# Will this change to a Trainium2 kernel pass its check?

The kernel runs 3 model parts in a row (jina, sd15, granite350) on the 8 cores of one Trainium2 chip. It is written with Tile and Bass and kept as a source tree under src/, which a build step joins into one file. The check builds it, runs it in the instruction-level simulator with the race detector on, and compares the outputs with a reference. The source before the change passes.

## The change

~~~diff
--- a/src/common/consts.py
+++ b/src/common/consts.py
@@ -10,17 +10,26 @@
     c.eye, c.ones = r.place("eye", [128, 128]), r.place("ones", [128, 128])
     c.ramp = r.place("ramp", [128, 128], F32)
     c.sign = r.place("sign", [128, 1], F32)
+    c.sign_row, c.own_row = r.place("sign_row", [1, 1], F32), r.place("own_row", [1, 4])
     c.eps = {e: r.place(f"eps{e}", [128, 1], F32) for e in (1e-05, 1e-06)}
     c.raw = [r.place(f"vec_raw{i}", [128, 128]) for i in range(2)]
     c.vec = [r.place(f"vec{i}", [128, 128], F32) for i in range(2)]
     return c
 def load_own(k):
-    sign = k.nc.inline_tensor(np.repeat(np.array([[1.0], [-1.0]], np.float32), 128, axis=1), name="sign_table")
-    slope = k.ins["jina_slope"][:].partition_broadcast(128)
+    c = k.const
+    sign = k.nc.inline_tensor(np.array([[1.0], [-1.0]], np.float32), name="sign_table")
     k.stream.load("load_own", [
-        (k.const.sign, k.const.sign[:], sign[bass.ds(k.parity, 1), :].rearrange("a p -> p a")),
-        (k.jina.slope_b, k.jina.slope_b[:], slope),
+        (c.sign_row, c.sign_row[:], sign[bass.ds(k.parity, 1), :]), (c.own_row, c.own_row[:, 0:3], k.ins["jina_slope"][:].unsqueeze(0)),
     ])
+def spread_own(k, bank):
+    c, slope = k.const, k.jina.slope
+    with Section(k, "own", c.sign_row, c.own_row, c.ones, c.sign, slope, bank) as s:
+        d = s.dve(k.dve.tensor_copy(out=c.own_row[:, 3:4], in_=c.sign_row[:]))
+        k.pe.wait_ge(s.DVE, d)
+        n = s.pe(k.pe.matmul(bank[:, 0:4], lhsT=c.ones[0:1, :], rhs=c.own_row[:], start=True, stop=True))
+        k.dve.wait_ge(s.PE, n)
+        s.dve(k.dve.tensor_scalar(out=slope[:], in0=bank[:, 0:3], scalar1=-1.0, scalar2=None, op0=ALU.mult))
+        s.dve(k.dve.tensor_copy(out=c.sign[:], in_=bank[:, 3:4]))
 def make(k):
     c = k.const
     with Section(k, "consts", *c.eps.values()) as s:
--- a/src/granite/load.py
+++ b/src/granite/load.py
@@ -8,8 +8,8 @@
     return w, w[:], k.ins[f"granite350_w_{name}"][:, :].rearrange(TILED, p=128)
 def past_keys(k, half, after):
     k.stream.load("g_load_keys", _past(k, "k", k.granite.past)[2 * half : 2 * half + 2], after=after)
-def past_values(k, after):
-    k.stream.load("g_load_values", _past(k, "v", k.granite.values), after=after)
+def past_values(k, first, last, after):
+    k.stream.load("g_load_values", _past(k, "v", k.granite.values)[first:last], after=after)
 def weights(k, names, after):
     t = k.granite
     tensors = {"q": t.wq, "k": t.wk, "v": t.wv, "o": t.wo, "gate": t.w_gate, "up": t.w_up, "down": t.w_down}
--- a/src/jina/attend.py
+++ b/src/jina/attend.py
@@ -12,9 +12,7 @@
         s.act(k.act.activation(out=t.gap[:, 1, :], in_=t.gap[:, 1, :], func=ACT.Abs, bias=k.const.sign[:]))
 def biases(k):
     t = k.jina
-    with Section(k, "j_bias", t.gap, t.slope, t.slope_b, *t.bias) as s:
-        d = s.dve(k.dve.tensor_scalar(out=t.slope[:], in0=t.slope_b[:], scalar1=-1.0, scalar2=None, op0=ALU.mult))
-        k.dve.wait_ge(s.DVE, d)
+    with Section(k, "j_bias", t.gap, t.slope, *t.bias) as s:
         for c in range(3):
             s.dve(k.dve.tensor_scalar(out=t.bias[c][:], in0=t.gap[:], scalar1=t.slope[:, c : c + 1], scalar2=None, op0=ALU.mult))
 def window(slot):
@@ -25,15 +23,17 @@
         for i, slot in enumerate(p.part.slots) for c in range(3)
     ]
 def scores(k, u, bank):
-    t, b = k.jina, u.b
+    t = k.jina
     rows = slice(64, 128) if u.c == 1 else slice(0, 64)
     q, key = (t.q_c, t.k_c) if u.c == 2 else (t.q_ab, t.k_ab)
-    both = lambda ap: ap.rearrange("p (a j) -> p a j", a=2)
-    with Section(k, "j_scores", q, key, t.bias[u.c], t.s[b], t.low[b]) as s:
+    with Section(k, "j_scores", q, key, bank) as s:
         for lo, hi in ((0, 512), (512, 768)):
             last = k.pe.matmul(bank[:, lo:hi], lhsT=q[rows, 128 * u.slot : 128 * u.slot + 128], rhs=key[rows, lo:hi], start=True, stop=True)
-        n = s.pe(last)
-        k.dve.wait_ge(s.PE, n)
+        s.pe(last)
+def weigh(k, u, bank):
+    t, b = k.jina, u.b
+    both = lambda ap: ap.rearrange("p (a j) -> p a j", a=2)
+    with Section(k, "j_weigh", t.bias[u.c], t.s[b], t.low[b]) as s:
         d = s.dve(k.dve.tensor_tensor_reduce(
             out=both(t.s[b][:]), in0=both(bank[:, 0:768]), in1=t.bias[u.c][:, :, window(u.slot)],
             scale=-1.0, scalar=3.0e38, op0=ALU.add, op1=ALU.min, accum_out=t.low[b][:],
@@ -42,14 +42,16 @@
         k.act.wait_ge(s.DVE, d)
         a = s.act(k.act.activation(out=t.p[b][:], in_=t.s[b][:], func=ACT.Exp, bias=t.low[b][:], scale=-1.0, accum_out=t.sum[b][:]))
         s.out(s.ACT, a, t.p[b], t.sum[b])
+def invert(k, u):
+    t, b, diag = k.jina, u.b, k.jina.diag[u.d]
+    with Section(k, "j_invert", t.sum[b], t.inv[b], diag, k.const.eye) as s:
+        d = s.dve(k.dve.reciprocal(out=t.inv[b][:], in_=t.sum[b][:]))
+        k.dve.wait_ge(s.DVE, d)
+        s.dve(k.dve.tensor_scalar(out=diag[:], in0=k.const.eye[:], scalar1=t.inv[b][:], scalar2=None, op0=ALU.mult))
 def turn(k, u):
     t, b, b4, b5, pt, diag = k.jina, u.b, k.ps.b4, k.ps.b5, k.jina.pt[u.d], k.jina.diag[u.d]
-    with Section(k, "j_turn", pt, t.sum[b], t.inv[b], k.const.eye) as s:
+    with Section(k, "j_turn", pt) as s:
         at = lambda j: slice(128 * j, 128 * j + 128)
-        d = s.dve(k.dve.reciprocal(out=t.inv[b][:], in_=t.sum[b][:]))
-        k.dve.wait_ge(s.DVE, d)
-        d = s.dve(k.dve.tensor_scalar(out=diag[:], in0=k.const.eye[:], scalar1=t.inv[b][:], scalar2=None, op0=ALU.mult))
-        k.pe.wait_ge(s.DVE, d)
         for j in range(4):
             last = mm.turn(k, b4[:, at(j)], t.p[b][:, at(j)], diag[:])
         n = s.pe(last)
--- a/src/jina/load.py
+++ b/src/jina/load.py
@@ -9,7 +9,10 @@
     x = k.ins["jina_x"][:, :].rearrange("(s p two) f -> two s p f", two=2, p=128)
     mine, other = (x[bass.ds(at, 1)][0] for at in (k.parity, k.sp.snap(1 - k.parity)))
     slots = [(t.x[i], t.x[i][:], (mine if i < 3 else other)[i % 3]) for i in range(6)]
-    k.stream.load("j_load_x", [*slots, _weight(k, t.wq, "q"), _weight(k, t.wv, "v")])
+    k.stream.load("j_load_x", slots)
+def others(k):
+    t = k.jina
+    k.stream.load("j_load_wqv", [_weight(k, t.wq, "q"), _weight(k, t.wv, "v")])
 def own(k):
     t, ins = k.jina, k.ins
     loads, at = [], 0
--- a/src/jina/plan.py
+++ b/src/jina/plan.py
@@ -26,7 +26,6 @@
     third = r.place("j_s2", [128, D], F32), r.place("j_p2", [128, D])
     r.used = after
     t.slope = r.place("j_slope", [128, 3], F32)
-    t.slope_b = r.place("j_slope_b", [128, 3])
     t.bias = [r.place(f"j_bias{c}", [128, 2, 640], F32) for c in range(3)]
     t.k_ab, t.k_c = r.place("j_k_ab", [128, D]), r.place("j_k_c", [64, D])
     t.q_ab, t.q_c = r.place("j_q_ab", [128, 384]), r.place("j_q_c", [64, 384])
--- a/src/jina/qkv.py
+++ b/src/jina/qkv.py
@@ -6,6 +6,10 @@
     t = k.jina
     with Section(k, "j_turn_x", *t.x, t.x_t, k.const.eye, k.ps.P0, k.ps.P1) as s:
         _turn(k, s)
+def keys(k):
+    t = k.jina
+    with Section(k, "j_keys", t.x_t, t.wk, k.ps.P0) as s:
+        s.pe(_features(k, k.ps.P0, t.wk, 0, 128, 768))
 def project(k):
     t, ps = k.jina, k.ps
     used = (t.x_t, t.wq, t.wk, t.wv, t.k_ab, t.k_c, t.q_ab, t.q_c, t.v, k.const.vec[0], ps.P0, ps.P1, ps.b4, ps.b5, ps.b6, ps.b7)
@@ -32,8 +36,6 @@
 def _project(k, s):
     t, ps = k.jina, k.ps
     col = lambda name, i, rows: vectors.column(k, name, i, rows)
-    n = s.pe(_features(k, ps.P0, t.wk, 0, 128, 768))
-    k.dve.wait_ge(s.PE, n)
     s.dve(k.dve.tensor_scalar(out=t.k_ab[:], in0=ps.P0[:, 0:768], scalar1=col("jina_b_k", 0, 128), scalar2=None, op0=ALU.add))
     n = s.pe(_features(k, ps.b4, t.wq, 0, 128, 384))
     k.dve.wait_ge(s.PE, n)
--- a/src/schedule.py
+++ b/src/schedule.py
@@ -41,7 +41,7 @@
     warm(k, pair, 3, 512)
 def _begin(k):
     name = lambda layer: [n for n, _ in layer]
-    t = k.jina
+    t, ps = k.jina, k.ps
     j_load.keys(k)
     consts.make(k)
     k.dve.memset(k.sd15.wcq[:, :, 640:688], 0.0)
@@ -52,128 +52,133 @@
     k.parity = k.sp.snap(k.pid & 1)
     j_load.positions(k)
     consts.load_own(k)
+    j_load.others(k)
     vectors.load(k, name(jina.VECTORS)[:3], "act")
     ffn.table(k, ffn.LOGS)
-    warm(k, k.ps.b7, 10)
+    warm(k, ps.b7, 10)
     vectors.load(k, name(jina.VECTORS)[3:], "sp")
+    j_qkv.turn(k)
+    j_qkv.keys(k)
+    consts.spread_own(k, ps.b6)
     j_attend.gaps(k)
-    j_qkv.turn(k)
-    vectors.make(k, 0, k.ps.b7)
+    vectors.make(k, 0, ps.b7)
     vectors.load(k, name(sd15.VECTORS + granite.VECTORS), "act")
     j_load.own(k)
     s_load.memory(k)
     s_load.own(k, None)
     s_load.cross(k, None)
     g_keys.shift_table(k)
+    j_qkv.project(k)
     j_attend.biases(k)
-    j_qkv.project(k)
     g_load.past_keys(k, 0, None)
-    g_load.past_keys(k, 1, None)
 def _jina(k):
     t, ps = k.jina, k.ps
     crit, rest = t.crit, t.rest
-    a, b, c = j_attend.scores, j_attend.turn, j_attend.mix
+    s, x, r, b, c = (lambda i, *bank, f=f: f(k, u[i], *bank) for f in (j_attend.scores, j_attend.weigh, j_attend.invert, j_attend.turn, j_attend.mix))
     u = j_attend.units(crit, 0) + j_attend.units(rest, 3)
-    a(k, u[0], ps.P0), a(k, u[1], ps.P1), warm(k, ps.b6, 3), a(k, u[2], ps.P0), warm(k, ps.b6, 2)
-    b(k, u[0]), warm(k, ps.b6, 1), c(k, u[0]), b(k, u[1]), warm(k, ps.b6, 1), c(k, u[1]), b(k, u[2]), warm(k, ps.b6, 1), c(k, u[2])
+    s(0, ps.P0), s(1, ps.P1), x(0, ps.P0), x(1, ps.P1), s(2, ps.P0), r(0), r(1), b(0), x(2, ps.P0)
+    c(0), b(1), r(2), c(1), b(2), c(2)
     exchange.scatter(k, crit.mix_in[:], crit.mix[:])
     j_mixer.own_rows(k)
-    s_memory.make(k)
-    a(k, u[3], ps.P0), warm(k, ps.P1, 4, 512)
+    s(3, ps.P0), x(3, ps.P0), warm(k, ps.P1, 4, 512)
     j_mixer.project(k, crit)
     _norm(k, j_mixer.job(k, crit, "a"), ps.P1)
     exchange.gather(k, crit.all[:], crit.x1_b[:].rearrange(FLAT))
-    exchange.gather(k, k.sd15.cross[:], k.sd15.pack[:], "side")
     ffn.table(k, ffn.TANH)
     j_mixer.add_bias(k, crit)
-    a(k, u[4], ps.P0), a(k, u[5], ps.P1), b(k, u[3]), c(k, u[3]), b(k, u[4]), c(k, u[4]), a(k, u[6], ps.P0)
+    r(3), b(3), s(4, ps.P0), x(4, ps.P0), c(3), s(5, ps.P1), x(5, ps.P1), s(6, ps.P0), x(6, ps.P0)
     s_load.feed(k, crit.all)
+    g_load.past_keys(k, 1, None)
     banks = (ps.P1[:, 0:512], 0), (ps.P1[:, 512:1024], 1), (ps.b6[:], 2)
     ffn.whole(k, j_mixer.net(k, crit), (ps.P1, ps.b6), banks)
     ffn.table(k, ffn.LOGS)
     exchange.scatter(k, crit.sums[:], crit.all[:])
-    b(k, u[5]), a(k, u[7], ps.P0), c(k, u[5]), b(k, u[6]), c(k, u[6])
+    r(4), r(5), b(4), c(4), b(5), r(6), c(5), b(6), c(6)
     vectors.make(k, 1, ps.b4)
     j_mixer.total(k, crit)
     _norm(k, j_mixer.job(k, crit, "m"), ps.P1)
 def _sd15(k):
     t, ps, rest, crit = k.sd15, k.ps, k.jina.rest, k.jina.crit
     every, sums = t.all[:, :, 0:160], t.sums[:, :, 0:160]
-    a, b, c, u = j_attend.scores, j_attend.turn, j_attend.mix, j_attend.units(rest, 3)
+    u = j_attend.units(rest, 3)[4:]
+    s, x, r, b, c = (lambda i, *bank, f=f: f(k, u[i - 7], *bank) for f in (j_attend.scores, j_attend.weigh, j_attend.invert, j_attend.turn, j_attend.mix))
     net = j_mixer.net(k, rest)
     _norm(k, s_own.first_job(k, crit.y_t), ps.P1)
     exchange.gather(k, every, t.h[:].rearrange(FLAT))
-    b(k, u[4]), c(k, u[4]), a(k, u[5], ps.P0)
+    s(7, ps.P0), x(7, ps.P0), s(8, ps.P0), x(8, ps.P0), r(7), b(7), c(7)
     s_own.residual(k, crit.y_t)
-    rows_out.turn(k, crit.y_t, crit.y, 6, 32, ps.P0)
-    rows_out.send(k, "j_crit", crit.y, 32, 768, k.outs[0][0:256, :])
     s_own.scores(k)
-    b(k, u[5]), c(k, u[5])
+    r(8), b(8), c(8)
+    g_load.weights(k, "q", t.qk)
     exchange.scatter(k, rest.mix_in[:], rest.mix[:], "side")
-    g_load.weights(k, "qkv", t.qk)
     s_own.values(k)
     exchange.scatter(k, sums, every)
+    s_memory.make(k)
+    exchange.gather(k, k.sd15.cross[:], k.sd15.pack[:], "side")
+    rows_out.turn(k, crit.y_t, crit.y, 6, 32, ps.P0)
     j_mixer.project(k, rest)
-    norm.layer(k, j_mixer.job(k, rest, "a"))
-    exchange.gather(k, rest.all[:], rest.x1_b[:].rearrange(FLAT), "side")
-    g_load.weights(k, "o", t.sums)
+    g_load.weights(k, "kvo", t.sums)
     s_cross.total(k)
     _norm(k, s_cross.job(k, "c"), ps.P1)
-    ffn.table(k, ffn.TANH)
+    norm.center(k, j_mixer.job(k, rest, "a"))
     s_cross.add_bias(k, "sd15_b_co")
     s_cross.scores(k)
-    ffn.part_gate(k, net, 0)
+    norm.finish(k, j_mixer.job(k, rest, "a"))
+    exchange.gather(k, rest.all[:], rest.x1_b[:].rearrange(FLAT), "side")
     s_cross.values(k)
-    ffn.part_up(k, net, 0)
-    ffn.table(k, ffn.LOGS)
     s_cross.project(k)
     g_keys.rotation(k)
     _norm(k, s_cross.job(k, "m"), ps.P1)
     exchange.gather(k, every, t.h[:].rearrange(FLAT))
+    rows_out.send(k, "j_crit", crit.y, 32, 768, k.outs[0][0:256, :])
     ffn.table(k, ffn.TANH)
     s_cross.add_bias(k, "sd15_b_down")
     j_mixer.add_bias(k, rest)
-    ffn.part_gate(k, net, 1), ffn.part_up(k, net, 1)
-    g_load.past_values(k, t.all)
+    ffn.part_gate(k, net, 0), ffn.part_up(k, net, 0)
+    g_load.past_values(k, 0, 3, t.all)
     ffn.whole(k, s_feed.net(k), (ps.P1, ps.b6, ps.b7), ((ps.b7[:], 0), (ps.P1[:, 0:512], 0), (ps.P1[:, 512:1024], 1)))
     exchange.scatter(k, sums, every)
-    ffn.part_gate(k, net, 2), ffn.part_up(k, net, 2)
-    ffn.table(k, ffn.LOGS)
-    g_keys.turn(k, 0)
+    ffn.part_gate(k, net, 1), ffn.part_up(k, net, 1)
+    g_load.past_values(k, 3, 4, t.sums)
+    g_load.weights(k, ("gate", "up", "down"), None)
     s_feed.total(k)
 def _granite(k):
     t, ps, rest, crit = k.granite, k.ps, k.jina.rest, k.jina.crit
     every, sums = t.all[:, :, 0:128], t.sums[:, :, 0:128]
     net = j_mixer.net(k, rest)
     g_project.start(k, k.sd15.y_t)
+    ffn.table(k, ffn.LOGS)
     norm.rms(k, g_project.job(k, "a"))
-    g_keys.turn(k, 1), g_keys.turn(k, 2)
-    g_load.weights(k, ("gate", "up", "down"), k.sd15.y_t)
-    rows_out.turn(k, k.sd15.y_t, k.sd15.y, 5, 32, ps.P0)
-    rows_out.send(k, "s", k.sd15.y, 32, 640, k.outs[1][:, :])
+    for i in range(3):
+        g_keys.turn(k, i)
     g_project.project(k)
     for i in range(3, 8):
         g_keys.turn(k, i)
+    ffn.table(k, ffn.TANH)
     g_attend.scores(k)
-    warm(k, ps.P0, 4)
+    ffn.part_gate(k, net, 2)
     g_attend.weights(k)
-    warm(k, ps.P0, 2)
+    ffn.part_up(k, net, 2)
     g_attend.values(k)
-    for m in range(6):
-        ffn.part_down(k, net, m)
-    exchange.scatter(k, rest.sums[:], rest.all[:], "side")
+    rows_out.turn(k, k.sd15.y_t, k.sd15.y, 5, 32, ps.P0)
+    rows_out.send(k, "s", k.sd15.y, 32, 640, k.outs[1][:, :])
+    ffn.table(k, ffn.LOGS)
     g_feed.out_project(k)
     norm.rms(k, g_project.job(k, "m"))
     exchange.gather(k, every, t.h[:].rearrange(FLAT))
     ffn.table(k, ffn.TANH)
+    for m in range(6):
+        ffn.part_down(k, net, m)
     ffn.whole(k, g_feed.net(k), (ps.P1, ps.b6, ps.b7), ((ps.b6[:], 0), (ps.b7[:], 0)))
     exchange.scatter(k, sums, every)
+    exchange.scatter(k, rest.sums[:], rest.all[:], "side")
     ffn.table(k, ffn.LOGS)
+    warm(k, ps.P1, 5)
+    g_feed.total(k)
+    rows_out.turn(k, t.y_t, t.y, 8, 16, ps.P1)
+    rows_out.send(k, "g", t.y, 16, 1024, k.outs[2][:, :], parity=False, stream=None)
     j_mixer.total(k, rest)
     norm.layer(k, j_mixer.job(k, rest, "m"))
     rows_out.turn(k, rest.y_t, rest.y, 6, 64, ps.P0)
-    g_feed.total(k)
-    rows_out.turn(k, t.y_t, t.y, 8, 16, ps.P0)
-    rows_out.send(k, "g", t.y, 16, 1024, k.outs[2][:, :], parity=False, stream=None)
     rows_out.send(k, "j_rest", rest.y, 64, 768, k.outs[0][256:768, :])
 
~~~

## Review

The change reorders src/schedule.py, splits attention scores, and builds sign and slope by a matrix product. Nothing of the source has been read yet. Which files does src hold?

~~~text
$ wc -l src/*
    1 src/NAME
  206 src/build.py
   50 src/common/arena.py
   37 src/common/consts.py
   11 src/common/ctx.py
   12 src/common/exchange.py
  101 src/common/ffn.py
    7 src/common/mm.py
   51 src/common/norm.py
   19 src/common/rows_out.py
   27 src/common/section.py
   19 src/common/softmax.py
   26 src/common/stream.py
   40 src/common/vectors.py
    7 src/common/warm.py
   89 src/granite/attend.py
    9 src/granite/config.py
   31 src/granite/feed.py
   36 src/granite/keys.py
   16 src/granite/load.py
   34 src/granite/plan.py
   46 src/granite/project.py
   85 src/jina/attend.py
   22 src/jina/config.py
   24 src/jina/load.py
   55 src/jina/mixer.py
   56 src/jina/plan.py
   55 src/jina/qkv.py
    8 src/main.py
  178 src/schedule.py
   12 src/sd15/config.py
   69 src/sd15/cross.py
   20 src/sd15/feed.py
   21 src/sd15/load.py
   20 src/sd15/memory.py
   77 src/sd15/own.py
   33 src/sd15/plan.py
 1610 total
~~~

The listing shows src/schedule.py at 178 lines and src/common/section.py at 27. How does src/common/section.py order one job after another, and what do its arguments guard?

~~~text
$ cat -n src/common/section.py | sed -n '1,27p'
1	class Section:
2	    def __init__(self, k, name, *used):
3	        self.used, self.ended, self.done, self.total = used, [], {}, {}
4	        self.PE, self.ACT, self.DVE, self.POOL = k.sems
5	        self._body = k.tc.tile_critical(name=name, done=self.done)
6	    def __enter__(self):
7	        self._body.__enter__()
8	        return self
9	    def __exit__(self, kind, *rest):
10	        if kind is None:
11	            for sem, n in self.total.items():
12	                self.done.setdefault((sem, n), []).extend(t[:] for t in self.used)
13	        return self._body.__exit__(kind, *rest)
14	    def out(self, sem, count, *tensors):
15	        self.done.setdefault((sem, count), []).extend(t[:] for t in tensors)
16	    def _count(self, sem, inst):
17	        inst.then_inc(sem, 1)
18	        self.total[sem] = self.total.get(sem, 0) + 1
19	        return self.total[sem]
20	    def pe(self, inst):
21	        return self._count(self.PE, inst)
22	    def act(self, inst):
23	        return self._count(self.ACT, inst)
24	    def dve(self, inst):
25	        return self._count(self.DVE, inst)
26	    def pool(self, inst):
27	        return self._count(self.POOL, inst)
~~~

Section registers its used tiles as done at final counts on shared semaphores. The diff splits j_scores and moves slope and diag work into new sections. What do the unchanged sections of src/jina/attend.py declare, and which engines wait on which in gaps, biases, scores, turn and mix?

~~~text
$ cat -n src/jina/attend.py | sed -n '1,80p'
1	from types import SimpleNamespace
2	from concourse import mybir
3	from src.common import mm, vectors
4	from src.common.section import Section
5	ACT, ALU = mybir.ActivationFunctionType, mybir.AluOpType
6	def gaps(k):
7	    t = k.jina
8	    with Section(k, "j_gaps", t.gap, k.const.sign) as s:
9	        n = s.pool(k.pool.iota(t.gap[:], [[0, 2], [2, 640]], base=-512, channel_multiplier=-2, allow_small_or_imprecise_dtypes=True))
10	        k.act.wait_ge(s.POOL, n)
11	        s.act(k.act.activation(out=t.gap[:, 0, :], in_=t.gap[:, 0, :], func=ACT.Abs))
12	        s.act(k.act.activation(out=t.gap[:, 1, :], in_=t.gap[:, 1, :], func=ACT.Abs, bias=k.const.sign[:]))
13	def biases(k):
14	    t = k.jina
15	    with Section(k, "j_bias", t.gap, t.slope, t.slope_b, *t.bias) as s:
16	        d = s.dve(k.dve.tensor_scalar(out=t.slope[:], in0=t.slope_b[:], scalar1=-1.0, scalar2=None, op0=ALU.mult))
17	        k.dve.wait_ge(s.DVE, d)
18	        for c in range(3):
19	            s.dve(k.dve.tensor_scalar(out=t.bias[c][:], in0=t.gap[:], scalar1=t.slope[:, c : c + 1], scalar2=None, op0=ALU.mult))
20	def window(slot):
21	    return slice(256 - 128 * slot, 640 - 128 * slot)
22	def units(p, first):
23	    return [
24	        SimpleNamespace(p=p, i=i, slot=slot, c=c, b=(first + 3 * i + c) % 3, d=(first + 3 * i + c) % 2)
25	        for i, slot in enumerate(p.part.slots) for c in range(3)
26	    ]
27	def scores(k, u, bank):
28	    t, b = k.jina, u.b
29	    rows = slice(64, 128) if u.c == 1 else slice(0, 64)
30	    q, key = (t.q_c, t.k_c) if u.c == 2 else (t.q_ab, t.k_ab)
31	    both = lambda ap: ap.rearrange("p (a j) -> p a j", a=2)
32	    with Section(k, "j_scores", q, key, t.bias[u.c], t.s[b], t.low[b]) as s:
33	        for lo, hi in ((0, 512), (512, 768)):
34	            last = k.pe.matmul(bank[:, lo:hi], lhsT=q[rows, 128 * u.slot : 128 * u.slot + 128], rhs=key[rows, lo:hi], start=True, stop=True)
35	        n = s.pe(last)
36	        k.dve.wait_ge(s.PE, n)
37	        d = s.dve(k.dve.tensor_tensor_reduce(
38	            out=both(t.s[b][:]), in0=both(bank[:, 0:768]), in1=t.bias[u.c][:, :, window(u.slot)],
39	            scale=-1.0, scalar=3.0e38, op0=ALU.add, op1=ALU.min, accum_out=t.low[b][:],
40	        ))
41	        s.out(s.DVE, d, bank)
42	        k.act.wait_ge(s.DVE, d)
43	        a = s.act(k.act.activation(out=t.p[b][:], in_=t.s[b][:], func=ACT.Exp, bias=t.low[b][:], scale=-1.0, accum_out=t.sum[b][:]))
44	        s.out(s.ACT, a, t.p[b], t.sum[b])
45	def turn(k, u):
46	    t, b, b4, b5, pt, diag = k.jina, u.b, k.ps.b4, k.ps.b5, k.jina.pt[u.d], k.jina.diag[u.d]
47	    with Section(k, "j_turn", pt, t.sum[b], t.inv[b], k.const.eye) as s:
48	        at = lambda j: slice(128 * j, 128 * j + 128)
49	        d = s.dve(k.dve.reciprocal(out=t.inv[b][:], in_=t.sum[b][:]))
50	        k.dve.wait_ge(s.DVE, d)
51	        d = s.dve(k.dve.tensor_scalar(out=diag[:], in0=k.const.eye[:], scalar1=t.inv[b][:], scalar2=None, op0=ALU.mult))
52	        k.pe.wait_ge(s.DVE, d)
53	        for j in range(4):
54	            last = mm.turn(k, b4[:, at(j)], t.p[b][:, at(j)], diag[:])
55	        n = s.pe(last)
56	        k.act.wait_ge(s.PE, n)
57	        a = s.act(k.act.copy(out=pt[:, 0:512], in_=b4[:]))
58	        for j in range(2):
59	            last = mm.turn(k, b5[:, at(j)], t.p[b][:, at(4 + j)], diag[:])
60	        n = s.pe(last)
61	        s.out(s.PE, n, t.p[b], diag)
62	        k.dve.wait_ge(s.PE, n)
63	        d = s.dve(k.dve.tensor_copy(out=pt[:, 512:768], in_=b5[:, 0:256]))
64	        s.out(s.ACT, a, b4)
65	        s.out(s.DVE, d, b5)
66	def mix(k, u):
67	    t, p, pt, half = k.jina, u.p, k.jina.pt[u.d], u.p.part.half
68	    bank = k.ps.b5 if u.c == 2 else k.ps.b7
69	    rows = slice(64, 128) if u.c == 1 else slice(0, 64)
70	    out = bank[0:64, 384:512] if u.c == 2 else bank[rows, 0:128]
71	    with Section(k, "j_mix", t.v, bank, *([k.const.vec[0], p.mix] if u.c else [])) as s:
72	        n = s.pe(mm.acc(k, out, ((t.v[:, j, 64 * u.c : 64 * u.c + 64], pt[:, 128 * j : 128 * j + 128]) for j in range(6))))
73	        s.out(s.PE, n, pt)
74	        if u.c == 0:
75	            return
76	        blocks = 128 // half
77	        dst = p.mix[:, blocks * u.i : blocks * (u.i + 1), :]
78	        split = lambda ap: ap.rearrange("p (s i) -> p s i", i=half)
79	        if u.c == 1:
80	            k.act.wait_ge(s.PE, n)
~~~

Section opens tile_critical with a dictionary named done. Which lines of docs describe done, the waits at the entry of a section, semaphores used in more than one section, and a tile that a section does not list?

~~~text
$ grep -rnE 'tile_critical.*done|`done|done=|keepalive_nop|manual_schedule' docs
(library or docs, not printed)
~~~

The search pointed to docs/trainium-docs/programming-models/02-tile.md lines 118 to 194: section values count from entry and sections may share a semaphore. What do those lines say about entry waits, unlisted tiles and the order of operations inside a section?

~~~text
$ cat -n docs/trainium-docs/programming-models/02-tile.md | sed -n '116,190p'
(library or docs, not printed)
~~~

The open hazard is the split of norm.center and norm.finish for rest around s_cross.scores. Which bank and tiles does src/common/norm.py keep between the halves?

~~~text
$ cat -n src/common/norm.py | sed -n '1,51p'
1	from concourse import mybir
2	from src.common import mm, vectors
3	from src.common.section import Section
4	ACT, ALU = mybir.ActivationFunctionType, mybir.AluOpType
5	def _sums(k, ps, x, tiles):
6	    return mm.acc(k, ps, ((k.const.ones[:], x[:, m, :]) for m in range(tiles)))
7	def _wide(ap, j):
8	    return ap.unsqueeze(1).to_broadcast([128, j.tiles, j.n])
9	def center(k, j):
10	    t, mean = j.t, j.bank[:, 0 : j.n]
11	    with Section(k, "center", *j.src, t.c, t.w, t.q, j.bank, k.const.ones, vectors.tile_of(k, j.gain)) as s:
12	        p = s.pe(_sums(k, mean, j.z_b, j.tiles))
13	        k.dve.wait_ge(s.PE, p)
14	        d = s.dve(k.dve.scalar_tensor_tensor(out=t.c[:], in0=_wide(mean, j), scalar=-1.0 / j.dim, in1=j.z, op0=ALU.mult, op1=ALU.add))
15	        k.act.wait_ge(s.DVE, d)
16	        s.act(k.act.activation(out=t.q[:], in_=t.c[:], func=ACT.Square))
17	        k.dve.wait_ge(s.DVE, d)
18	        s.dve(k.dve.tensor_tensor(out=t.w[:], in0=t.c[:], in1=vectors.columns(k, j.gain, j.tiles, j.n), op=ALU.mult))
19	def _inverse(k, s, j, at=None):
20	    t, var = j.t, j.bank[:, 0 : j.n]
21	    if at:
22	        k.pe.wait_ge(s.ACT, at)
23	    p = s.pe(_sums(k, var, t.q, j.tiles))
24	    k.act.wait_ge(s.PE, p)
25	    a = s.act(k.act.activation(out=t.r[:, 0], in_=var, func=ACT.Ln, bias=k.const.eps[j.eps][:], scale=1.0 / j.dim))
26	    k.act.wait_ge(s.ACT, a)
27	    return s.act(k.act.activation(out=t.r[:, 1], in_=t.r[:, 0], func=ACT.Exp, scale=-0.5))
28	def finish(k, j):
29	    t = j.t
30	    with Section(k, "finish", t.w, t.q, t.r, t.c, j.bank, k.const.ones, k.const.eps[j.eps], vectors.tile_of(k, j.bias)) as s:
31	        a = _inverse(k, s, j)
32	        k.dve.wait_ge(s.ACT, a)
33	        d = s.dve(k.dve.tensor_tensor(out=t.c[:], in0=t.w[:], in1=_wide(t.r[:, 1], j), op=ALU.mult))
34	        k.dve.wait_ge(s.DVE, d)
35	        for out, tensor in j.outs:
36	            d = s.dve(k.dve.tensor_tensor(out=out, in0=t.c[:], in1=vectors.columns(k, j.bias, j.tiles, j.n), op=ALU.add))
37	            s.out(s.DVE, d, tensor)
38	def layer(k, j):
39	    center(k, j)
40	    finish(k, j)
41	def rms(k, j):
42	    t = j.t
43	    with Section(k, "rms", *j.src, t.w, t.q, t.r, j.bank, k.const.ones, k.const.eps[j.eps], vectors.tile_of(k, j.gain)) as s:
44	        a = s.act(k.act.activation(out=t.q[:], in_=j.z, func=ACT.Square))
45	        d = s.dve(k.dve.tensor_tensor(out=t.w[:], in0=j.z, in1=vectors.columns(k, j.gain, j.tiles, j.n), op=ALU.mult))
46	        a = _inverse(k, s, j, a)
47	        k.dve.wait_ge(s.ACT, a)
48	        k.dve.wait_ge(s.DVE, d)
49	        (out, tensor), = j.outs
50	        d = s.dve(k.dve.tensor_tensor(out=out, in0=t.w[:], in1=_wide(t.r[:, 1], j), op=ALU.mult))
51	        s.out(s.DVE, d, tensor)
~~~

finish recomputes its bank; only w and q pass from center, so that split carries no PSUM content. Still open are banks in ffn parts and the rest sums. Which banks and tiles do project, job, net, add_bias and total of src/jina/mixer.py use?

~~~text
$ cat -n src/jina/mixer.py | sed -n '1,55p'
1	from types import SimpleNamespace
2	from concourse import mybir
3	from src.common import ffn, mm, vectors
4	from src.common.section import Section
5	from src.jina.config import D, EPS, TILES
6	ACT, ALU = mybir.ActivationFunctionType, mybir.AluOpType
7	def banks(k, p):
8	    return (k.ps.P1, k.ps.b6) if p.part.first == 0 else (k.ps.P0, k.ps.b5)
9	def own_rows(k):
10	    t, bank, eye = k.jina, k.ps.P1, k.const.eye
11	    with Section(k, "j_own", t.xo, t.xo_t, bank, eye, k.const.vec[0]) as s:
12	        for m in range(TILES):
13	            last = mm.turn(k, bank[:, 128 * m : 128 * m + 96], t.xo[:, 128 * m : 128 * m + 128], eye[0:96, 0:96])
14	        n = s.pe(last)
15	        k.dve.wait_ge(s.PE, n)
16	        view = bank[:, 0:768].rearrange("p (m r) -> p m r", m=TILES)[:, :, 0:96]
17	        s.dve(k.dve.tensor_tensor(out=t.xo_t[:], in0=view, in1=vectors.columns(k, "jina_b_o", TILES, 96), op=ALU.add))
18	def _added(k, s, p, n, base):
19	    rows = p.part.rows
20	    view = banks(k, p)[0][:, 0 : TILES * rows].rearrange("p (m r) -> p m r", m=TILES)
21	    k.dve.wait_ge(s.PE, n)
22	    for out in (p.z_b, p.z):
23	        d = s.dve(k.dve.tensor_tensor(out=out[:], in0=view, in1=base, op=ALU.add))
24	        s.out(s.DVE, d, out)
25	def project(k, p):
26	    t, rows, half = k.jina, p.part.rows, p.part.half
27	    wide, _ = banks(k, p)
28	    first = 0 if p.part.first == 0 else 32
29	    with Section(k, "j_project", t.wo_ab, t.wo_c, t.xo_t, p.mix_in, wide) as s:
30	        for m in range(TILES):
31	            cols = slice(128 * m, 128 * m + 128)
32	            ab = ((t.wo_ab[:, g, cols], p.mix_in[:, 2 * g : 2 * g + 2, 0:half]) for g in range(4))
33	            c = ((t.wo_c[:, g, cols], p.mix_in[:, 2 * g : 2 * g + 2, half : 2 * half]) for g in range(4))
34	            last = mm.acc(k, wide[:, rows * m : rows * m + rows], (*ab, *c))
35	        _added(k, s, p, s.pe(last), t.xo_t[:, :, first : first + rows])
36	def job(k, p, x):
37	    outs = [(p.x1_b[:], p.x1_b), (p.x1[:], p.x1)] if x == "a" else [(p.y_t[:], p.y_t)]
38	    return SimpleNamespace(
39	        z=p.z[:], z_b=p.z_b[:], src=(p.z, p.z_b), bank=banks(k, p)[1], t=p, tiles=TILES, n=p.part.rows, dim=D,
40	        gain=f"jina_g_{x}", bias=f"jina_b_{x}", eps=EPS, outs=outs,
41	    )
42	def add_bias(k, p):
43	    with Section(k, "j_bias_down", p.x1, k.const.vec[0]) as s:
44	        s.dve(k.dve.tensor_tensor(out=p.x1[:], in0=p.x1[:], in1=vectors.columns(k, "jina_b_down", TILES, p.part.rows), op=ALU.add))
45	def total(k, p):
46	    wide, _ = banks(k, p)
47	    with Section(k, "j_total", p.sums, p.x1, wide, k.const.eye) as s:
48	        _added(k, s, p, s.pe(ffn.total(k, p.sums, wide[:, 0 : TILES * p.part.rows])), p.x1[:])
49	def net(k, p):
50	    t = k.jina
51	    x = p.all[:].rearrange("p r (m i) -> p m r i", m=TILES)
52	    return SimpleNamespace(
53	        name="jina", act="gelu", tiles=TILES, widths=(128, 128, 128), n=8 * p.part.rows, x=lambda f: x[:, f], every=p.all,
54	        gate=t.w_gate, up=t.w_up, down=t.w_down, tmp=p.big, hid=p.hid, out=x,
55	    )
~~~

For rest, project and total take P0 and the norm takes b5, lines 8, 27, 39 and 46 of src/jina/mixer.py, so the finish placed between s_cross.scores and s_cross.values writes b5. Do s_cross.scores and s_cross.values of src/sd15/cross.py carry anything in b5 or P0?

~~~text
$ cat -n src/sd15/cross.py | sed -n '1,69p'
1	from types import SimpleNamespace
2	from concourse import mybir
3	from src.common import ffn, mm, softmax, vectors
4	from src.common.section import Section
5	from src.sd15.config import D, EPS, HEADS, MEM, ROWS, SCALE, TILES, WIDTH
6	ALU = mybir.AluOpType
7	FLAT = TILES * ROWS
8	def _added(k, s, y, n):
9	    t = k.sd15
10	    k.dve.wait_ge(s.PE, n)
11	    view = y.rearrange("p (m r) -> p m r", m=TILES)
12	    d = s.dve(k.dve.tensor_tensor(out=t.z_b[:], in0=view, in1=t.x[:], op=ALU.add))
13	    s.out(s.DVE, d, t.z_b)
14	    k.dve.wait_ge(s.DVE, d)
15	    s.dve(k.dve.tensor_tensor(out=t.x[:], in0=view, in1=t.x[:], op=ALU.add))
16	def job(k, x):
17	    t = k.sd15
18	    return SimpleNamespace(
19	        z=t.x[:], z_b=t.z_b[:], src=(t.x, t.z_b), bank=k.ps.b6, t=t, tiles=TILES, n=ROWS, dim=D, gain=f"sd15_g_{x}",
20	        bias=f"sd15_b_{x}", eps=EPS, outs=[(t.h[:], t.h)],
21	    )
22	def add_bias(k, name):
23	    t = k.sd15
24	    with Section(k, "s_bias", t.x, k.const.vec[1]) as s:
25	        s.dve(k.dve.tensor_tensor(out=t.x[:], in0=t.x[:], in1=vectors.columns(k, name, TILES, ROWS), op=ALU.add))
26	def total(k):
27	    t, bank = k.sd15, k.ps.P1
28	    with Section(k, "s_total_own", t.sums, t.x, k.const.eye, bank) as s:
29	        _added(k, s, bank[:, 0:FLAT], s.pe(ffn.total(k, t.sums[:, :, 0:FLAT], bank[:, 0:FLAT])))
30	def _head(ap, h):
31	    return ap[:, ROWS * h : ROWS * h + ROWS]
32	def scores(k):
33	    t, ps = k.sd15, k.ps
34	    one, two = ps.P1[:, 0:512], ps.P1[:, 512:1024]
35	    with Section(k, "s_cross", t.h, t.wcq, t.cross, t.cross_q, t.low, t.neg, t.sum, t.inv, k.const.eye, ps.P1) as s:
36	        for h in range(HEADS):
37	            last = mm.acc(k, _head(one, h), ((t.wcq[:, f, WIDTH * h : WIDTH * h + 128], t.h[:, f, :]) for f in range(TILES)))
38	        n = s.pe(last)
39	        k.act.wait_ge(s.PE, n)
40	        a = s.act(k.act.copy(out=t.cross_q[:], in_=one[0:WIDTH, 0 : HEADS * ROWS]))
41	        k.pe.wait_ge(s.ACT, a)
42	        for h in range(HEADS):
43	            g, j = divmod(h, 4)
44	            last = k.pe.matmul(two[32 * j : 32 * j + 32, MEM * g : MEM * g + MEM], lhsT=_head(t.cross_q, h), rhs=t.cross[0:WIDTH, h, 0:MEM], start=True, stop=True, tile_position=(0, 32 * j))
45	        n = s.pe(last)
46	        a, d = softmax.rows(k, s, two[:, 0 : 2 * MEM].rearrange("p (g n) -> p g n", g=2), t.p[:, :, 0:MEM], t, 2, SCALE, n)
47	        s.out(s.ACT, a, t.p)
48	        s.out(s.DVE, d, *t.diag)
49	def values(k):
50	    t, ps = k.sd15, k.ps
51	    mix = ps.P1[0:WIDTH, 0 : HEADS * ROWS]
52	    with Section(k, "s_cross_values", t.cross, t.cross_mix, t.p, t.pt, *t.diag, ps.P1, ps.b6) as s:
53	        for g in range(2):
54	            last = mm.turn(k, ps.b6[:, 128 * g : 128 * g + 128], t.p[:, g, 0:MEM], t.diag[g][:])
55	        n = s.pe(last)
56	        k.act.wait_ge(s.PE, n)
57	        a = s.act(k.act.copy(out=t.pt[:, 0], in_=ps.b6[:, 0:256]))
58	        k.pe.wait_ge(s.ACT, a)
59	        for h in range(HEADS):
60	            last = k.pe.matmul(_head(mix, h), lhsT=t.cross[:, h, MEM : MEM + WIDTH], rhs=t.pt[:, 0, 32 * h : 32 * h + 32], start=True, stop=True)
61	        n = s.pe(last)
62	        k.act.wait_ge(s.PE, n)
63	        s.act(k.act.copy(out=t.cross_mix[:], in_=mix))
64	def project(k):
65	    t, bank = k.sd15, k.ps.P1
66	    with Section(k, "s_project", t.wco, t.cross_mix, t.x, bank) as s:
67	        for m in range(TILES):
68	            last = mm.acc(k, bank[:, ROWS * m : ROWS * m + ROWS], ((t.wco[:, h, 128 * m : 128 * m + 128], t.cross_mix[:, ROWS * h : ROWS * h + ROWS]) for h in range(HEADS)))
69	        _added(k, s, bank[:, 0:FLAT], s.pe(last))
~~~

s_cross.scores and values keep their data in P1, b6 and SBUF, so b5 is free for the rest finish there. The gate and up parts of piece 2 of rest now stand between g_attend.scores, weights and values, and the s rows go through P0 after values. Which PSUM banks does src/granite/attend.py hold across those jobs?

~~~text
$ cat -n src/granite/attend.py | sed -n '14,89p'
14	def scores(k):
15	    t, ps, c, v = k.granite, k.ps, k.const, _views(k)
16	    with Section(k, "g_scores", *t.keys, t.q2, t.prod, t.st, *t.diag, t.low, t.high, c.eye, c.ones, ps.P1, ps.b6, ps.b7) as s:
17	        out = v.scores[:, 0:512].rearrange("p (a b h) -> p a b h", a=2, b=B)
18	        for i in range(PAIRS):
19	            b, h = divmod(i, KV)
20	            heads = slice(4 * h, 4 * h + 4)
21	            last = k.pe.matmul(out[:, :, b, heads], lhsT=t.keys[i // 16][:, i % 16, :], rhs=t.q2[:, :, b, heads], start=i == 0, stop=False, skip_group_check=True)
22	        n = s.pe(last)
23	        k.act.wait_ge(s.PE, n)
24	        a = s.act(k.act.copy(out=t.st[:], in_=v.scores[:]))
25	        for g in range(2):
26	            k.pe.matmul(v.rows[:, g : g + 1], lhsT=t.prod[:, 128 * g : 128 * g + 128], rhs=c.ones[0:64, 0:1], start=True, stop=True)
27	        k.pe.matmul(v.new, lhsT=c.ones[0:64, 0:64], rhs=t.prod[:], start=True, stop=False, skip_group_check=True)
28	        k.pe.wait_ge(s.ACT, a)
29	        for g in range(2):
30	            for parity in range(2):
31	                at = 256 * parity + 128 * g
32	                last = mm.turn(k, v.turned[:, 256 * g + 128 * parity :][:, 0:128], t.st[:, at : at + 128], c.eye[:])
33	        _maxima(k, s, s.pe(last), v.turned, v.rows)
34	def weights(k):
35	    t, ps, c, v = k.granite, k.ps, k.const, _views(k)
36	    with Section(k, "g_weights", *t.diag, t.pt, t.p_new, c.ones, ps.b6, ps.b7) as s:
37	        for g in range(2):
38	            for parity in range(2):
39	                at = 256 * parity + 128 * g
40	                last = k.pe.matmul(v.scores[:, at : at + 128], lhsT=c.ones[:], rhs=t.diag[g][:], start=False, stop=True, skip_group_check=True)
41	        n = s.pe(last)
42	        for g in range(2):
43	            last = k.pe.matmul(v.new[:, 128 * g : 128 * g + 128], lhsT=c.ones[:, 0:64], rhs=t.diag[g][:], start=False, stop=True, skip_group_check=True)
44	        m = s.pe(last)
45	        k.act.wait_ge(s.PE, n)
46	        a = s.act(k.act.activation(out=t.pt[:].rearrange("p a b h -> p (a b h)"), in_=v.scores[:], func=ACT.Exp, scale=SCALE))
47	        s.out(s.ACT, a, t.pt)
48	        k.act.wait_ge(s.PE, m)
49	        s.act(k.act.activation(out=t.p_new[:], in_=v.new, func=ACT.Exp, scale=SCALE))
50	def values(k):
51	    t, c, v = k.granite, k.const, _views(k)
52	    with Section(k, "g_values", *t.values, t.pt, t.p_new, t.inv, t.add, t.odd, t.v_new, t.mix, c.ones, k.ps.P1) as s:
53	        for i in range(PAIRS):
54	            b, h = divmod(i, KV)
55	            last = k.pe.matmul(v.mix[:, :, i], lhsT=t.values[i // 16][:, i % 16, :], rhs=t.pt[:, :, b, 4 * h : 4 * h + 4], start=True, stop=True)
56	        m = s.pe(last)
57	        n = s.pe(mm.acc(k, v.sums, ((c.ones[:, 0:64], t.pt[:, parity].rearrange("p b h -> p (b h)")) for parity in range(2))))
58	        _normalize(k, s, n, m, v.mix, v.sums)
59	def _maxima(k, s, at, turned, rows):
60	    t = k.granite
61	    k.dve.wait_ge(s.PE, at)
62	    d = s.dve(k.dve.tensor_reduce(out=t.low[:], in_=turned.rearrange("p (g n) -> p g n", g=2), axis=AX.X, op=ALU.max))
63	    k.dve.wait_ge(s.DVE, d)
64	    d = s.dve(k.dve.tensor_tensor(out=t.high[:], in0=t.low[:], in1=rows, op=ALU.max))
65	    k.dve.wait_ge(s.DVE, d)
66	    d = s.dve(k.dve.tensor_scalar(out=t.low[:], in0=t.high[:], scalar1=-1.0, scalar2=None, op0=ALU.mult))
67	    k.dve.wait_ge(s.DVE, d)
68	    for g in range(2):
69	        s.dve(k.dve.tensor_scalar(out=t.diag[g][:], in0=k.const.eye[:], scalar1=t.low[:, g : g + 1], scalar2=None, op0=ALU.mult))
70	def _normalize(k, s, n, m, mix, sums):
71	    t = k.granite
72	    value = t.v_new[:].rearrange("p b h -> p (b h)").unsqueeze(2).to_broadcast([64, 64, 4])
73	    quads = lambda ap: ap.rearrange("p (q g) -> p q g", g=4)
74	    d = s.dve(k.dve.tensor_tensor(out=quads(t.add[:]), in0=quads(t.p_new[:]), in1=value, op=ALU.mult))
75	    k.act.wait_ge(s.PE, m)
76	    a = s.act(k.act.copy(out=quads(t.odd[:]), in_=mix[64:128, 1]))
77	    k.dve.wait_ge(s.PE, m)
78	    k.dve.wait_ge(s.DVE, d)
79	    d = s.dve(k.dve.tensor_tensor(out=quads(t.add[:]), in0=mix[0:64, 0], in1=quads(t.add[:]), op=ALU.add))
80	    k.dve.wait_ge(s.PE, n)
81	    e = s.dve(k.dve.tensor_tensor(out=t.inv[:], in0=t.p_new[:], in1=sums, op=ALU.add))
82	    k.dve.wait_ge(s.DVE, e)
83	    e = s.dve(k.dve.reciprocal(out=t.inv[:], in_=t.inv[:]))
84	    k.dve.wait_ge(s.ACT, a)
85	    d = s.dve(k.dve.tensor_tensor(out=t.add[:], in0=t.odd[:], in1=t.add[:], op=ALU.add))
86	    k.dve.wait_ge(s.DVE, d)
87	    for w in range(2):
88	        pick = lambda ap: ap.rearrange("p (b t w) -> p w t b", b=B, w=2)[:, w]
89	        s.dve(k.dve.tensor_tensor(out=t.mix[64 * w : 64 * w + 64], in0=pick(t.add[:]), in1=pick(t.inv[:]), op=ALU.mult))
~~~

g_attend.scores leaves accumulators in b6 and b7, which g_attend.weights continues with start=False, and part_gate for piece 2 of rest now runs between them. Which banks and hidden tiles do part_gate, part_up, part_down and whole of src/common/ffn.py use?

~~~text
$ cat -n src/common/ffn.py | sed -n '22,101p'
22	    a = s.act(k.act.activation(out=g, in_=gate[0:w], func=ACT.Identity, bias=bias))
23	    k.dve.wait_ge(s.ACT, a)
24	    d = s.dve(k.dve.scalar_tensor_tensor(out=u, in0=q, scalar=C0 / C1, in1=g, op0=ALU.add, op1=ALU.mult))
25	    k.act.wait_ge(s.DVE, d)
26	    return s.act(k.act.activation(out=u, in_=u, func=ACT.Tanh, scale=C1)), d
27	def _up(k, s, net, m, up, at, tanh, d):
28	    w, n = net.widths[m], net.n
29	    g, q, u = (v[0:w, 0:n] for v in net.tmp[m % len(net.tmp)])
30	    k.dve.wait_ge(s.PE, at)
31	    if d:
32	        k.dve.wait_ge(s.DVE, d)
33	    d = s.dve(k.dve.scalar_tensor_tensor(out=q, in0=up[0:w], scalar=vectors.column(k, f"{net.name}_b_up", m, w), in1=g, op0=ALU.add, op1=ALU.mult))
34	    if tanh:
35	        k.dve.wait_ge(s.ACT, tanh)
36	    k.dve.wait_ge(s.DVE, d)
37	    return s.dve(k.dve.scalar_tensor_tensor(out=net.hid[m][0:w, 0:n], in0=u, scalar=1.0, in1=q, op0=ALU.add, op1=ALU.mult))
38	def _silu(k, s, net, m, gate, up, at):
39	    w, n = net.widths[m], net.n
40	    g, _, u = (v[0:w, 0:n] for v in net.tmp[m % len(net.tmp)])
41	    k.act.wait_ge(s.PE, at)
42	    a = s.act(k.act.activation(out=u, in_=gate[0:w], func=ACT.Tanh, scale=0.5))
43	    k.dve.wait_ge(s.ACT, a)
44	    d = s.dve(k.dve.scalar_tensor_tensor(out=g, in0=u, scalar=1.0, in1=gate[0:w], op0=ALU.add, op1=ALU.mult))
45	    k.dve.wait_ge(s.DVE, d)
46	    return s.dve(k.dve.tensor_tensor(out=net.hid[m][0:w, 0:n], in0=g, in1=up[0:w], op=ALU.mult))
47	def whole(k, net, tensors, acc):
48	    ps, n, units = k.ps, net.n, len(net.widths)
49	    banks = (ps.P1[:, 0:512], ps.P1[:, 512:1024], ps.b6[:])
50	    with Section(k, "ffn", *used(k, net, range(units)), net.down, *tensors) as s:
51	        at = []
52	        for m in range(units):
53	            gate, up = banks[m][:, 0:n], banks[m][:, n : 2 * n]
54	            _acc(k, net, net.gate, m, gate)
55	            p = s.pe(_acc(k, net, net.up, m, up))
56	            at.append(_silu(k, s, net, m, gate, up, p) if net.act == "silu" else _up(k, s, net, m, up, p, *_gate(k, s, net, m, gate, p)))
57	        per, done = 512 // n, [0] * len(acc)
58	        for h in range(units):
59	            k.pe.wait_ge(s.DVE, at[h])
60	            for i, (bank, free) in enumerate(acc):
61	                if free > h:
62	                    continue
63	                tiles = range(per * i, min(per * i + per, net.tiles))
64	                for unit in range(done[i], h + 1):
65	                    last = _sums(k, net, unit, tiles, bank)
66	                done[i] = h + 1
67	                if h == units - 1:
68	                    _leave(k, s, net, tiles, bank, s.pe(last), i % 2 == 0)
69	def _sums(k, net, unit, tiles, bank):
70	    n, w = net.n, net.widths[unit]
71	    for i, m in enumerate(tiles):
72	        last = k.pe.matmul(
73	            bank[:, n * i : n * i + n], lhsT=net.down[0:w, unit, 128 * m : 128 * m + 128], rhs=net.hid[unit][0:w, 0:n],
74	            start=unit == 0 and i == 0, stop=unit == len(net.widths) - 1, skip_group_check=True,
75	        )
76	    return last
77	def _leave(k, s, net, tiles, bank, at, on_act):
78	    src = bank[:, 0 : net.n * len(tiles)].rearrange("p (m r i) -> p m r i", m=len(tiles), r=8)
79	    dst = net.out[:, tiles[0] : tiles[-1] + 1]
80	    if on_act:
81	        k.act.wait_ge(s.PE, at)
82	        return s.act(k.act.mul(dst, src, 0.5))
83	    k.dve.wait_ge(s.PE, at)
84	    return s.dve(k.dve.tensor_scalar(out=dst, in0=src, scalar1=0.5, scalar2=None, op0=ALU.mult))
85	def part_gate(k, net, m):
86	    g, q, u = net.tmp[m % len(net.tmp)]
87	    with Section(k, "ffn_gate", net.every, net.gate, g, q, u, vectors.tile_of(k, f"{net.name}_b_gate"), k.ps.P0) as s:
88	        gate = k.ps.P0[:, 0:512]
89	        _gate(k, s, net, m, gate, s.pe(_acc(k, net, net.gate, m, gate)))
90	def part_up(k, net, m):
91	    with Section(k, "ffn_up", net.every, net.up, *net.tmp[m % len(net.tmp)], net.hid[m], vectors.tile_of(k, f"{net.name}_b_up"), k.ps.b4) as s:
92	        up = k.ps.b4[:]
93	        _up(k, s, net, m, up, s.pe(_acc(k, net, net.up, m, up)), None, None)
94	def part_down(k, net, m):
95	    bank = (k.ps.b4, k.ps.b5)[m % 2]
96	    with Section(k, "ffn_down", net.every, *net.hid, net.down, bank) as s:
97	        for unit in range(len(net.widths)):
98	            last = _sums(k, net, unit, (m,), bank[:])
99	        _leave(k, s, net, (m,), bank[:], s.pe(last), m % 2 == 0)
100	def total(k, parts, out):
101	    return mm.acc(k, out, ((k.const.eye[:], parts[:, r, :]) for r in range(8)))
~~~

part_gate uses P0, part_up b4, part_down b4 and b5, and whole P1, b6 and the banks passed in acc. The rest parts between g_attend.scores and values thus leave the accumulators in b6 and b7 alone, and the crit call of whole, with P1 and b6, leaves j_mix's b7. The change removes a wait in _project. Do later waits in src/jina/qkv.py still guard P0 and the order of its readers?

~~~text
$ cat -n src/jina/qkv.py | sed -n '1,55p'
1	from concourse import mybir
2	from src.common import mm, vectors
3	from src.common.section import Section
4	ACT, ALU = mybir.ActivationFunctionType, mybir.AluOpType
5	def turn(k):
6	    t = k.jina
7	    with Section(k, "j_turn_x", *t.x, t.x_t, k.const.eye, k.ps.P0, k.ps.P1) as s:
8	        _turn(k, s)
9	def project(k):
10	    t, ps = k.jina, k.ps
11	    used = (t.x_t, t.wq, t.wk, t.wv, t.k_ab, t.k_c, t.q_ab, t.q_c, t.v, k.const.vec[0], ps.P0, ps.P1, ps.b4, ps.b5, ps.b6, ps.b7)
12	    with Section(k, "j_qkv", *used) as s:
13	        _project(k, s)
14	def _turn(k, s):
15	    t, free = k.jina, []
16	    for i in range(6):
17	        bank = (k.ps.P0, k.ps.P1)[i % 2]
18	        if i >= 2:
19	            k.pe.wait_ge(*free[i - 2])
20	        for f in range(6):
21	            last = mm.turn(k, bank[:, 128 * f : 128 * f + 128], t.x[i][:, 128 * f : 128 * f + 128], k.const.eye[:])
22	        n = s.pe(last)
23	        k.dve.wait_ge(s.PE, n)
24	        src = bank[:, 0:768].rearrange("p (f r) -> p f r", f=6)
25	        free.append((s.DVE, s.dve(k.dve.tensor_copy(out=t.x_t[:, :, 128 * i : 128 * i + 128], in_=src))))
26	def _features(k, ps, w, lo, hi, n):
27	    t = k.jina
28	    for a in range(0, n, 512):
29	        b = min(n, a + 512)
30	        last = mm.acc(k, ps[0 : hi - lo, a:b], ((w[:, f, lo:hi], t.x_t[:, f, a:b]) for f in range(6)))
31	    return last
32	def _project(k, s):
33	    t, ps = k.jina, k.ps
34	    col = lambda name, i, rows: vectors.column(k, name, i, rows)
35	    n = s.pe(_features(k, ps.P0, t.wk, 0, 128, 768))
36	    k.dve.wait_ge(s.PE, n)
37	    s.dve(k.dve.tensor_scalar(out=t.k_ab[:], in0=ps.P0[:, 0:768], scalar1=col("jina_b_k", 0, 128), scalar2=None, op0=ALU.add))
38	    n = s.pe(_features(k, ps.b4, t.wq, 0, 128, 384))
39	    k.dve.wait_ge(s.PE, n)
40	    q = s.dve(k.dve.tensor_scalar(out=t.q_ab[:], in0=ps.b4[:, 0:384], scalar1=col("jina_b_q", 0, 128), scalar2=0.125, op0=ALU.add, op1=ALU.mult))
41	    n = s.pe(_features(k, ps.P1, t.wk, 128, 192, 768))
42	    k.act.wait_ge(s.PE, n)
43	    s.act(k.act.activation(out=t.k_c[:], in_=ps.P1[0:64, 0:768], func=ACT.Identity, bias=col("jina_b_k", 1, 64)))
44	    n = s.pe(_features(k, ps.b5, t.wq, 128, 192, 384))
45	    k.dve.wait_ge(s.PE, n)
46	    s.dve(k.dve.tensor_scalar(out=t.q_c[:], in0=ps.b5[0:64, 0:384], scalar1=col("jina_b_q", 1, 64), scalar2=0.125, op0=ALU.add, op1=ALU.mult))
47	    for i, bank in enumerate((ps.b6, ps.b7, ps.b4)):
48	        if bank is ps.b4:
49	            k.pe.wait_ge(s.DVE, q)
50	        for j in range(2):
51	            block = slice(128 * (2 * i + j), 128 * (2 * i + j) + 128)
52	            last = mm.acc(k, bank[:, 192 * j : 192 * j + 192], ((t.x_t[:, f, block], t.wv[:, f, :]) for f in range(6)))
53	        n = s.pe(last)
54	        k.act.wait_ge(s.PE, n)
55	        s.act(k.act.copy(out=t.v[:, 2 * i : 2 * i + 2, :].rearrange("p a c -> p (a c)"), in_=bank[:, 0:384]))
~~~

j_keys lists x_t, wk and P0 at its PE count, so the DVE reader at line 37 keeps a Tile wait, and lines 41 to 55 do not write P0. Does the changed kernel pass, with the bodies of src/sd15/own.py still unread?

## Verdict

1. The change splits scores, turn and project into more sections, builds sign and slope through PE and b6, and reorders jobs and loads.
2. Before, waits inside a body ordered the split steps. Now the tiles listed in done do: scores lists bank, invert lists diag, and j_keys lists P0, so Tile adds the waits that the diff removes (02-tile.md lines 151 to 154).
3. PSUM in granite: g_attend keeps b6 and b7; part_gate takes P0 and part_up takes b4.
4. PSUM in sd15: the split rest norm takes b5 and carries only w and q, while s_cross uses P1 and b6.
5. PSUM in jina: ffn.whole on P1 and b6 spares b7 between units 3 and 4.
6. Softmax and diag slots: indices modulo 3 and 2 are rewritten after their readers in the new order.
7. Open: the DVE write of own_row[:, 3:4] lies beside the load of own_row[:, 0:3].

Forecast: passes.

## The check

~~~text
tile_stack_jina_sd15_granite350.py: 35 modules, 1460 lines
Relative error of output 0 in the simulator: 3.980e-03
Relative error of output 1 in the simulator: 7.099e-03
Relative error of output 2 in the simulator: 7.398e-03
1 passed
~~~

## What the pass rests on

The kernel passed with relative errors of 3.980e-03, 7.099e-03 and 7.398e-03. In spread_own one wait joins the DVE copy of the sign to the PE product that reads it. Does the PE wait occur once in src/common/consts.py, and does any line besides it order the two accesses?

~~~text
$ cat -n src/common/consts.py | sed -n '1,46p'
1	from types import SimpleNamespace
2	import numpy as np
3	from concourse import bass, mybir
4	from src.common.arena import F32
5	from src.common.section import Section
6	ALU = mybir.AluOpType
7	def place(arena):
8	    r = arena.consts
9	    c = SimpleNamespace()
10	    c.eye, c.ones = r.place("eye", [128, 128]), r.place("ones", [128, 128])
11	    c.ramp = r.place("ramp", [128, 128], F32)
12	    c.sign = r.place("sign", [128, 1], F32)
13	    c.sign_row, c.own_row = r.place("sign_row", [1, 1], F32), r.place("own_row", [1, 4])
14	    c.eps = {e: r.place(f"eps{e}", [128, 1], F32) for e in (1e-05, 1e-06)}
15	    c.raw = [r.place(f"vec_raw{i}", [128, 128]) for i in range(2)]
16	    c.vec = [r.place(f"vec{i}", [128, 128], F32) for i in range(2)]
17	    return c
18	def load_own(k):
19	    c = k.const
20	    sign = k.nc.inline_tensor(np.array([[1.0], [-1.0]], np.float32), name="sign_table")
21	    k.stream.load("load_own", [
22	        (c.sign_row, c.sign_row[:], sign[bass.ds(k.parity, 1), :]), (c.own_row, c.own_row[:, 0:3], k.ins["jina_slope"][:].unsqueeze(0)),
23	    ])
24	def spread_own(k, bank):
25	    c, slope = k.const, k.jina.slope
26	    with Section(k, "own", c.sign_row, c.own_row, c.ones, c.sign, slope, bank) as s:
27	        d = s.dve(k.dve.tensor_copy(out=c.own_row[:, 3:4], in_=c.sign_row[:]))
28	        k.pe.wait_ge(s.DVE, d)
29	        n = s.pe(k.pe.matmul(bank[:, 0:4], lhsT=c.ones[0:1, :], rhs=c.own_row[:], start=True, stop=True))
30	        k.dve.wait_ge(s.PE, n)
31	        s.dve(k.dve.tensor_scalar(out=slope[:], in0=bank[:, 0:3], scalar1=-1.0, scalar2=None, op0=ALU.mult))
32	        s.dve(k.dve.tensor_copy(out=c.sign[:], in_=bank[:, 3:4]))
33	def make(k):
34	    c = k.const
35	    with Section(k, "consts", *c.eps.values()) as s:
36	        d = s.dve(k.dve.memset(c.ones[:], 1.0))
37	        s.out(s.DVE, d, c.ones)
38	        n = s.pool(k.pool.iota(c.ramp[:], [[1, 128]], base=0, channel_multiplier=-1, allow_small_or_imprecise_dtypes=True))
39	        for t in c.raw:
40	            d = s.dve(k.dve.memset(t[:], 0.0))
41	            s.out(s.DVE, d, t)
42	        k.dve.wait_ge(s.POOL, n)
43	        d = s.dve(k.dve.tensor_scalar(out=c.eye[:], in0=c.ramp[:], scalar1=0.0, scalar2=None, op0=ALU.is_equal))
44	        s.out(s.DVE, d, c.eye, c.ramp)
45	        for e, t in c.eps.items():
46	            s.dve(k.dve.memset(t[:], e))
~~~

The wait stands once, at line 28 of src/common/consts.py; in lines 24 to 32 no other wait orders the DVE copy of line 27 before the PE product of line 29. Does the check report a race on own_row when that wait alone is removed?

Line 28 of src/common/consts.py makes PE wait for the DVE copy of the parity sign into own_row[:, 3:4]. Line 29 reads all four columns, and Tile adds no wait between instructions of one body. Without it PE still awaits the load of columns 0 to 2, which says nothing of column 3. The keys product ahead of it on PE likely gives the copy enough time, but time is no order, so the race detector should report a DVE write against a PE read.

~~~diff
--- a/src/common/consts.py
+++ b/src/common/consts.py
@@ -25,7 +25,6 @@
     c, slope = k.const, k.jina.slope
     with Section(k, "own", c.sign_row, c.own_row, c.ones, c.sign, slope, bank) as s:
         d = s.dve(k.dve.tensor_copy(out=c.own_row[:, 3:4], in_=c.sign_row[:]))
-        k.pe.wait_ge(s.DVE, d)
         n = s.pe(k.pe.matmul(bank[:, 0:4], lhsT=c.ones[0:1, :], rhs=c.own_row[:], start=True, stop=True))
         k.dve.wait_ge(s.PE, n)
         s.dve(k.dve.tensor_scalar(out=slope[:], in0=bank[:, 0:3], scalar1=-1.0, scalar2=None, op0=ALU.mult))
~~~

Data race likely: the build should succeed, and the run should stop with a RaceCondition on own_row between the DVE tensor_copy at line 27 and the PE matmul that follows it.

~~~text
tile_stack_jina_sd15_granite350.py: 35 modules, 1459 lines
E   concourse.bass_interp.WorkerRaceCondition: Worker process crashed during simulation: 1 (exit code 1), 2 (exit code 1), 3 (exit code 1), 4 (exit code 1), 5 (exit code 1), 6 (exit code 1), 7 (exit code 1), 8 (exit code 1)
E   Worker 1 raised bass_rust.RaceCondition: Single-core race (core 0)
E   READ(timed_kernel/own_row_99) without proper synchronization with prior op WRITE(timed_kernel/own_row_99) which is DVE instruction #17, but this READ is only synchronized with DVE instructions through #16.
E   Prior Instruction I-438 : DVE TensorCopy wait:S[dve_count]>=12 out=[dt.bfloat16@timed_kernel/own_row_99_set+3:[[4, 1], [1, 1]]] in=[dt.float32@timed_kernel/sign_row_98_set:[[1, 1], [1, 1]]]  update:S[dve_count]++1 layer=timed_kernel
E   Current Instruction I-439 :  PE Matmult wait:S[pe_count]>=8 out=[dt.float32@b6_set:[[512, 128], [1, 4]]] in=[dt.bfloat16@timed_kernel/own_row_99_set:[[4, 1], [1, 4]], dt.bfloat16@timed_kernel/ones_95_set:[[128, 1], [1, 128]]] start_tensor_calc=True stop_tensor_calc=True tile_size=(32, 128) tile_position=(0, 0)  update:S[pe_count]++1 layer=timed_kernel
E   Prior WRITE AP: PhysicalAccessPattern(ap=[[4, 1], [1, 1]], offset=3, dtype=dt.bfloat16, dynamic_ap_info=None, memref='timed_kernel/own_row_99', memsetref='timed_kernel/own_row_99_set', shape_register=None, bass_ap=None)
E   Current READ AP: PhysicalAccessPattern(ap=[[4, 1], [1, 4]], offset=0, dtype=dt.bfloat16, dynamic_ap_info=None, memref='timed_kernel/own_row_99', memsetref='timed_kernel/own_row_99_set', shape_register=None, bass_ap=None)
E   Shadow view of prior WRITE:104
E   Shadow view of current READ:126
E   Prior Instruction Traceback:
E     File "test_sim_stack_jina_sd15_granite350.py", line 1161, in test_tile_stack_jina_sd15_granite350
E       _rtest()
E     File "test_sim_stack_jina_sd15_granite350.py", line 867, in test_tile_stack_jina_sd15_granite350
E       _ret = tile_stack_jina_sd15_granite350_kernel(tc, ins, outs)
E     File "src/main.py:8, in tile_stack_jina_sd15_granite350_kernel
E       schedule__run(tc, ins, outs)
E     File "src/schedule.py:33, in schedule__run
E       schedule___begin(k)
E     File "src/schedule.py:62, in schedule___begin
E       common_consts__spread_own(k, ps.b6)
E     File "src/common/consts.py:27, in common_consts__spread_own
E       d = s.dve(k.dve.tensor_copy(out=c.own_row[:, 3:4], in_=c.sign_row[:]))
E   Current Instruction Traceback:
E     File "test_sim_stack_jina_sd15_granite350.py", line 1161, in test_tile_stack_jina_sd15_granite350
E       _rtest()
E     File "test_sim_stack_jina_sd15_granite350.py", line 867, in test_tile_stack_jina_sd15_granite350
E       _ret = tile_stack_jina_sd15_granite350_kernel(tc, ins, outs)
E     File "src/main.py:8, in tile_stack_jina_sd15_granite350_kernel
E       schedule__run(tc, ins, outs)
E     File "src/schedule.py:33, in schedule__run
E       schedule___begin(k)
E     File "src/schedule.py:62, in schedule___begin
E       common_consts__spread_own(k, ps.b6)
E     File "src/common/consts.py:28, in common_consts__spread_own
E       n = s.pe(k.pe.matmul(bank[:, 0:4], lhsT=c.ones[0:1, :], rhs=c.own_row[:], start=True, stop=True))
E   caused by RuntimeError: in instruction I-439: OpDebugInfo(OpDebugInfoData { op_name: None, tensorizer_id: None, filename: Some("tile_stack_jina_sd15_granite350.py"), lineno: Some(157), bass_funcname: Some("common_consts__spread_own"), kernel_name: Some("test_tile_stack_jina_sd15_granite350:timed_kernel"), 
E   (The other workers' errors are in this exception's `raised`, and on stderr.)
1 failed
~~~

## Why

In src/common/consts.py, spread_own copies the parity sign by DVE into own_row[:, 3:4], and a PE matmul then reads all four columns. The PE wait at line 28 for the DVE count orders the two. The changed kernel passed with this wait; with that line alone removed, worker 1 raised RaceCondition on own_row: the matmul was synchronized with DVE instructions through #16, while the copy was #17. The runs do not isolate the reordered schedule, the split attention sections, or the moved loads and exchanges.

In these runs, a DVE write followed by a PE read of the same tile in one section held with a PE wait on the DVE count between them, as in j_turn before the change and in spread_own after it, and failed when spread_own lost that wait.

Read before the verdict: src/common/section.py:1-27, src/jina/attend.py:1-80, docs/trainium-docs/programming-models/02-tile.md:116-190, src/common/norm.py:1-51, src/jina/mixer.py:1-55, src/sd15/cross.py:1-69, src/granite/attend.py:14-89, src/common/ffn.py:22-101, src/jina/qkv.py:1-55.
